# Will this change to a Trainium2 kernel pass its check?

The kernel runs 3 model parts in a row (opt, t5dec, granited) on the 8 cores of one Trainium2 chip. It is written with Tile and Bass and kept as a source tree under src/, which a build step joins into one file. The check builds it, runs it in the instruction-level simulator with the race detector on, and compares the outputs with a reference. The source before the change passes.

## The change

~~~diff
--- a/src/common/own.py
+++ b/src/common/own.py
@@ -2,7 +2,7 @@
 from src.common.matmul import chain_now
 from src.common.names import ACT, ALU, AX, BF16, CORES, F32, P
 from src.common.weave import TURN, Pe, Wait
-SCATTER, GATHER = (9.0, 6.5), (8.5, 6.0)
+SCATTER, GATHER = (11.0, 6.5), (10.5, 6.0)
 SUMMED, SCALED, TURNED = 4.2, 2.6, 1.0
 def collect(kit, part, x, chain, bias=None, on_pe=False, tag="x"):
     nc = kit.nc
--- a/src/common/stream.py
+++ b/src/common/stream.py
@@ -2,8 +2,8 @@
 from src.common.names import BF16, P
 from src.common.weave import At, Until
 RUN = 512
-DEPTH = (2, 6)
-RATE, DELAY = 0.2, 3.0
+DEPTH = (4, 6)
+RATE, DELAY = 0.24, 3.0
 class Load:
     def __init__(self, key, shape, parts, uses=1, run=None):
         self.key, self.shape, self.parts, self.uses, self.run = key, shape, parts, uses, run
--- a/src/opt/attention.py
+++ b/src/opt/attention.py
@@ -2,7 +2,7 @@
 from src.common.matmul import partial_rows, project
 from src.common.names import ALU, BF16, P
 from src.common.weave import TURN, Pe, Wait
-from src.opt.config import COLS
+from src.opt.config import COLS, RANKS
 def projections(kit, state, stream, layer, chunk, every):
     nc = kit.nc
     at = slice(chunk * P, (chunk + 1) * P)
@@ -34,7 +34,7 @@
 def attention(kit, state, stream, layer, chunk, every):
     q = yield from projections(kit, state, stream, layer, chunk, every)
     bias = state.cols[:, 2, layer, :]
-    mixed = yield from attend(kit, chunk, q, state.k, lambda b: state.v[:, b, :], (chunk + 1) * P, chunk * P, bias)
+    mixed = yield from attend(kit, RANKS[layer, 0][chunk], q, state.k, lambda b: state.v[:, b, :], (chunk + 1) * P, chunk * P, bias)
     w = stream.get("opt", layer, "o")
     part = yield from partial_rows(kit, lambda k: mixed[:, k, :], [w[:, 0, :], w[:, 1, :]])
     stream.done("opt", layer, "o")
--- a/src/opt/config.py
+++ b/src/opt/config.py
@@ -16,5 +16,6 @@
     "opt_b_up": (None, MESH),
     "opt_w_down": (None, MESH, None),
 }
+RANKS = {(0, 0): (0, 1, 2), (0, 1): (3, 4, 6), (1, 0): (5, 7, 9), (1, 1): (8, 10, 11)}
 VECTORS = ("g_a", "b_a", "b_o", "g_m", "b_m", "b_down")
 
--- a/src/opt/mlp.py
+++ b/src/opt/mlp.py
@@ -1,39 +1,42 @@
-from src.common.layout import BLOCKS, tokens_of
-from src.common.matmul import WIDE, chain, partial_rows, turn_columns
+from src.common.layout import SEG
+from src.common.matmul import WIDE, chain_now, partial_rows, project, turn_columns
 from src.common.names import ACT, ALU, BF16, P
-from src.common.weave import Rank, Wait
-from src.opt.config import CHUNKS, HIDDEN, LAYERS
-def mlp(kit, state, stream, layer, chunk, every):
+from src.common.weave import Wait
+from src.opt.config import HIDDEN
+LOADS = 4
+def mlp(kit, state, stream, layer, every):
     nc = kit.nc
-    yield from stream.need(*(("opt", layer, n, i) for n in ("up", "down") for i in range(4)))
-    up = [stream.get("opt", layer, "up", i) for i in range(4)]
+    key = lambda name, i: ("opt", layer, name, i)
     yield from kit.claim("hid")
+    yield from kit.claim("acc", 2)
     hid = kit.tile([P, HIDDEN], BF16, "hid")
-    for n in range(0, HIDDEN, WIDE):
-        yield from kit.claim("acc")
-        acc = kit.arena.acc([P, WIDE])
-        pairs = [(tokens_of(every[:], j), up[j % 8 // 2][:, j % 2, j // 8, n : n + WIDE]) for j in range(BLOCKS)]
-        pairs.append((state.pick[:, layer, :], state.up_bias[:, n : n + WIDE]))
-        yield from chain(kit, acc[:], pairs)
+    accs = [kit.arena.acc([P, WIDE]) for _ in range(HIDDEN // WIDE)]
+    for i in range(LOADS):
+        yield from stream.need(key("up", i))
+        up = stream.get(*key("up", i))
+        block = lambda n: lambda j: up[:, j % 2, j // SEG, n * WIDE : (n + 1) * WIDE]
+        order = [h * SEG + g for g in (2 * i, 2 * i + 1) for h in range(2)]
+        outs = [(acc[:], block(n), True) for n, acc in enumerate(accs)]
+        yield from project(kit, every, outs, None, order, i == 0, False)
+        stream.done(*key("up", i))
+    for n, acc in enumerate(accs):
+        at = slice(n * WIDE, (n + 1) * WIDE)
+        chain_now(kit, acc[:], [(state.pick[:, layer, :], state.up_bias[:, at])], opens=False)
         if kit.pick(WIDE) == "act":
-            nc.scalar.activation(hid[:, n : n + WIDE], acc[:], ACT.Relu)
+            nc.scalar.activation(hid[:, at], acc[:], ACT.Relu)
         else:
-            nc.vector.tensor_scalar(hid[:, n : n + WIDE], acc[:], 0.0, None, ALU.max)
-        kit.release("acc")
-    for i in range(4):
-        stream.done("opt", layer, "up", i)
+            nc.vector.tensor_scalar(hid[:, at], acc[:], 0.0, None, ALU.max)
+    kit.release("acc", 2)
     yield Wait(1.6)
     yield from kit.claim("hidT")
     turned = yield from turn_columns(kit, hid[:], HIDDEN // P, "hidT")
     kit.release("hid")
     yield Wait(1.6)
-    if layer == LAYERS - 1:
-        yield Rank(chunk + CHUNKS)
-    down = [stream.get("opt", layer, "down", i) for i in range(4)]
+    yield from stream.need(*(key("down", i) for i in range(LOADS)))
+    down = [stream.get(*key("down", i)) for i in range(LOADS)]
     part = yield from partial_rows(kit, lambda k: turned[:, k, :], [down[k // 2][:, k % 2, :] for k in range(HIDDEN // P)])
-    for i in range(4):
-        stream.done("opt", layer, "down", i)
+    for i in range(LOADS):
+        stream.done(*key("down", i))
     kit.release("hidT")
-    yield Rank(chunk)
     return part
 
--- a/src/opt/plan.py
+++ b/src/opt/plan.py
@@ -1,11 +1,15 @@
 from src.common.layout import plain_rows, weight_rows
 from src.common.stream import fine
 from src.opt.config import CHUNKS
-def loads(ins, layer):
+def attention_loads(ins, layer):
+    w = lambda name: ins[f"opt_w_{name}"][layer]
+    key = lambda name: ("opt", layer, name)
+    out = [fine(key(name), weight_rows(w(name)), CHUNKS) for name in "qkv"]
+    return out + [fine(key("o"), plain_rows(w("o")), CHUNKS)]
+def mlp_loads(ins, layer):
     w = lambda name: ins[f"opt_w_{name}"][layer]
     key = lambda *name: ("opt", layer, *name)
-    out = [fine(key(name), weight_rows(w(name)), CHUNKS) for name in "qkv"]
-    out.append(fine(key("o"), plain_rows(w("o")), CHUNKS))
+    out = []
     for i in range(4):
         out.append(fine(key("up", i), weight_rows(w("up"))[:, 2 * i : 2 * i + 2], CHUNKS))
     for i in range(4):
--- a/src/opt/stages.py
+++ b/src/opt/stages.py
@@ -1,9 +1,9 @@
 from src.common import own
 from src.common.layout import FEATS
 from src.common.names import BF16, F32, P
-from src.common.weave import Until
+from src.common.weave import Rank, Until
 from src.opt.attention import attention
-from src.opt.config import CHUNKS, EPS, LAYERS
+from src.opt.config import CHUNKS, EPS, LAYERS, RANKS
 from src.opt.mlp import mlp
 def chunk(kit, state, stream, c, out, results):
     vector = state.vector
@@ -11,12 +11,14 @@
     h = yield from own.layer_norm(kit, state.xs[c], sums, vector("g_a", 0), vector("b_a", 0), EPS, first=True)
     every = yield from own.share(kit, h, c)
     for layer in range(LAYERS):
+        yield Rank(RANKS[layer, 0][c])
         yield Until(lambda: state.keyed >= layer * CHUNKS + c)
         part = yield from attention(kit, state, stream, layer, c, every)
         x, sums = yield from own.collect(kit, part, state.xs[c], c, vector("b_o", layer))
         h = yield from own.layer_norm(kit, x, sums, vector("g_m", layer), vector("b_m", layer), EPS)
         every = yield from own.share(kit, h, c)
-        part = yield from mlp(kit, state, stream, layer, c, every)
+        yield Rank(RANKS[layer, 1][c])
+        part = yield from mlp(kit, state, stream, layer, every)
         if layer + 1 == LAYERS:
             results["down"] = results.get("down", 0) + 1
         x, sums = yield from own.collect(kit, part, x, c, vector("b_down", layer))
--- a/src/schedule.py
+++ b/src/schedule.py
@@ -16,6 +16,10 @@
 from src.t5dec import memory
 from src.t5dec import plan as t5_plan
 from src.t5dec import stages as t5
+def loads(ins):
+    out = opt_plan.attention_loads(ins, 0) + opt_plan.mlp_loads(ins, 0) + opt_plan.attention_loads(ins, 1)
+    out += t5_plan.memory_loads(ins) + opt_plan.mlp_loads(ins, 1)
+    return out + t5_plan.loads(ins) + granite_plan.loads(ins)
 def later(act, when):
     yield Wait(when)
     act()
@@ -25,7 +29,7 @@
 def run(tc, stack, ins, outs):
     kit = Kit(tc, stack)
     stream = kit.stream = Stream(kit)
-    stream.add(opt_plan.loads(ins, 0) + t5_plan.memory_loads(ins) + opt_plan.loads(ins, 1) + t5_plan.loads(ins) + granite_plan.loads(ins))
+    stream.add(loads(ins))
     first = OptState(kit, ins)
     kit.exchange = Exchange(kit, stack, outs[0].shape[0] + outs[1].shape[0])
     small = kit.nc.gpsimd
@@ -42,8 +46,8 @@
             weave.add(later(finish, when), -3)
         for c in range(CHUNKS):
             weave.add(opt.chunk(kit, first, stream, c, outs[0], given), c)
-        weave.add(memory.prepare(kit, second.memory, stream), -1)
-        weave.add(t5.decoder(kit, second, stream, given, outs[1], given), 3)
+        weave.add(memory.prepare(kit, second.memory, stream), 7.5)
+        weave.add(t5.decoder(kit, second, stream, given, outs[1], given), 12)
         for i in range(GRANITE_LAYERS):
             weave.add(turn_keys(kit, stream, i, third), 20 + i)
         weave.add(more_slots(stream, given), -4)
--- a/src/t5dec/attention.py
+++ b/src/t5dec/attention.py
@@ -28,7 +28,7 @@
     yield Wait(0.8)
     turned = yield from turn_columns(kit, rows[:], 4, "rows")
     yield Wait(0.8)
-    mixed = yield from attend(kit, 3, turned[:, 0:2, :], turned[:, 2:4, :], lambda b: values[:], P, 0)
+    mixed = yield from attend(kit, 12, turned[:, 0:2, :], turned[:, 2:4, :], lambda b: values[:], P, 0)
     return (yield from _output(kit, stream, "o", mixed))
 def cross_attention(kit, stream, every, memory):
     yield from stream.need(("t5", "cq"), ("t5", "co"))
@@ -43,6 +43,6 @@
     yield Wait(0.7)
     turned = yield from turn_columns(kit, rows[:], 2, "q")
     yield Wait(0.6)
-    mixed = yield from attend(kit, 3, turned[:], memory.keys[:], lambda b: memory.values[:, b, :], MEMORY)
+    mixed = yield from attend(kit, 12, turned[:], memory.keys[:], lambda b: memory.values[:, b, :], MEMORY)
     return (yield from _output(kit, stream, "co", mixed))
 
~~~

## Review

The diff makes src/opt/mlp.py claim "acc" twice at once and hold both accumulators across stream.need, and it changes DEPTH and adds ranks. Which lines of src/common claim, release, open or rank these resources?

~~~text
$ grep -rnE 'claim\(|release\(|DEPTH|Rank|\.acc\(|def |every_slots|more_slots' src/common
src/common/gates.py:5:def _times_sigmoid(kit, out, x, z, other, scale):
src/common/gates.py:12:def gelu_gate(kit, out, gate, up):
src/common/gates.py:22:def silu_gate(kit, out, gate, up, scale, tag):
src/common/kit.py:7:    def __init__(self, tc, stack):
src/common/kit.py:17:    def tile(self, shape, dtype, tag):
src/common/kit.py:19:    def after(self, later, earlier):
src/common/kit.py:22:    def phase(self, ins, us):
src/common/kit.py:26:    def flush(self, ins):
src/common/kit.py:29:    def claim(self, tag, count=1):
src/common/kit.py:33:    def release(self, tag, count=1):
src/common/kit.py:35:    def pick(self, size):
src/common/kit.py:40:    def copy(self, out, in_):
src/common/kit.py:47:    def transpose(self, out, in_):
src/common/arena.py:7:def _place(**tags):
src/common/arena.py:12:def _share(tag, over, size, bufs, skip=0):
src/common/arena.py:45:    def __init__(self, tc, stack):
src/common/arena.py:49:    def tile(self, shape, dtype, tag):
src/common/arena.py:52:    def _bank(self, name, place, shape, dtype):
src/common/arena.py:55:    def acc(self, shape, dtype=F32):
src/common/arena.py:57:    def att(self, shape, dtype=F32):
src/common/arena.py:59:    def turn(self, shape, dtype=BF16):
src/common/stream.py:5:DEPTH = (2, 6)
src/common/stream.py:8:    def __init__(self, key, shape, parts, uses=1, run=None):
src/common/stream.py:12:    def size(self):
src/common/stream.py:17:def whole(key, view, uses=1):
src/common/stream.py:21:def fine(key, view, uses=1):
src/common/stream.py:31:def empty(key, shape, uses=1):
src/common/stream.py:34:    def __init__(self, kit):
src/common/stream.py:41:    def add(self, loads):
src/common/stream.py:45:    def pump(self, always=False):
src/common/stream.py:59:    def _open(self, one, at):
src/common/stream.py:66:    def _start(self, one, select, view, us):
src/common/stream.py:69:        depth = DEPTH[self.windows]
src/common/stream.py:78:    def window(self, us, behind):
src/common/stream.py:82:    def force(self):
src/common/stream.py:84:    def loaded(self, *key):
src/common/stream.py:87:    def need(self, *keys):
src/common/stream.py:91:    def get(self, *key):
src/common/stream.py:94:    def done(self, *key):
src/common/stream.py:100:    def give(self, slots):
(99 lines in all)
~~~

The lines show DEPTH indexed by self.windows at src/common/stream.py:69 and the accumulator opener at src/common/arena.py:55; the list stopped at 40 of 99 lines, so the claim and Rank users are still open. How does src/common/stream.py place a load and order its transfer?

~~~text
$ cat -n src/common/stream.py | sed -n '1,80p'
1	from src.common.arena import SLOT, SLOTS
2	from src.common.names import BF16, P
3	from src.common.weave import At, Until
4	RUN = 512
5	DEPTH = (2, 6)
6	RATE, DELAY = 0.2, 3.0
7	class Load:
8	    def __init__(self, key, shape, parts, uses=1, run=None):
9	        self.key, self.shape, self.parts, self.uses, self.run = key, shape, parts, uses, run
10	        self.tile, self.slot, self.arrives, self.started = None, None, 0.0, 0
11	    @property
12	    def size(self):
13	        size = 1
14	        for n in self.shape:
15	            size *= n
16	        return size
17	def whole(key, view, uses=1):
18	    half = view.shape[1] // 2
19	    parts = [(lambda t, s=s: t[:, s], view[:, s]) for s in (slice(0, half), slice(half, view.shape[1])) if s.start < s.stop]
20	    return Load(key, list(view.shape[1:]), parts, uses)
21	def fine(key, view, uses=1):
22	    a, rest = view.shape[1], list(view.shape[2:])
23	    cut = RUN // 2
24	    if len(rest) == 2 and rest[1] == cut:
25	        parts = [(lambda t, h=h: t[:, :, h], view[:, :, h]) for h in range(rest[0])]
26	    else:
27	        names = " ".join(f"d{i}" for i in range(len(rest)))
28	        fold = lambda t, i: t[:, i].rearrange(f"p {names} -> p ({names})").rearrange("p (n c) -> p n c", c=cut)
29	        parts = [(lambda t, i=i: fold(t, i), fold(view, i)) for i in range(a)]
30	    return Load(key, [a, *rest], parts, uses, RUN)
31	def empty(key, shape, uses=1):
32	    return Load(key, shape, [], uses)
33	class Stream:
34	    def __init__(self, kit):
35	        self.kit = kit
36	        self.loads, self.by_key, self.next = [], {}, 0
37	        self.free = list(range(SLOTS))
38	        self.queued = 0.0
39	        self.windows, self.close, self.behind = False, 0.0, None
40	        self.recent = []
41	    def add(self, loads):
42	        for one in loads:
43	            self.by_key[one.key] = one
44	            self.loads.append(one)
45	    def pump(self, always=False):
46	        while self.next < len(self.loads):
47	            one = self.loads[self.next]
48	            if one.tile is None:
49	                if not self.free:
50	                    return
51	                self._open(one, self.free.pop(0))
52	            if one.started < len(one.parts):
53	                us = 2e-6 * P * one.size / len(one.parts) / RATE
54	                if self.windows and not always and max(self.queued, self.kit.weave.now) + us > self.close:
55	                    return
56	                self._start(one, *one.parts[one.started], us)
57	            if one.started == len(one.parts):
58	                self.next += 1
59	    def _open(self, one, at):
60	        size = one.size
61	        assert 2 * size <= SLOT, one.key
62	        names = [f"d{i}" for i in range(len(one.shape))]
63	        slot = self.kit.tile([P, SLOT // 2], BF16, f"w{at}")
64	        one.slot = at
65	        one.tile = slot[:, 0:size].rearrange(f"p ({' '.join(names)}) -> p {' '.join(names)}", **dict(zip(names, one.shape)))
66	    def _start(self, one, select, view, us):
67	        how = dict(max_dma_last_dim=one.run) if one.run else {}
68	        ins = self.kit.nc.sync.dma_start(out=select(one.tile), in_=view, **how)
69	        depth = DEPTH[self.windows]
70	        if len(self.recent) >= depth:
71	            self.kit.after(ins, self.recent[-depth])
72	        self.recent.append(ins)
73	        if self.behind is not None:
74	            self.kit.after(ins, self.behind)
75	        one.started += 1
76	        self.queued = max(self.queued, self.kit.weave.now) + us
77	        one.arrives = self.queued + DELAY
78	    def window(self, us, behind):
79	        if self.windows:
80	            self.close, self.behind = self.kit.weave.now + us, behind
~~~

The listed definition at src/common/arena.py:55 names the acc opener that the changed mlp now calls for both halves. How many acc banks exist, where do they lie, and which tags share bytes with hid, hidT or the stream slots?

~~~text
$ cat -n src/common/arena.py | sed -n '1,62p'
1	from src.common.names import BF16, F32, P
2	KB = 1024
3	SLOT = 8 * KB
4	SLOTS = 13
5	PLAN = {}
6	_at = 0
7	def _place(**tags):
8	    global _at
9	    for tag, (size, bufs) in tags.items():
10	        PLAN[tag] = (_at, size, bufs)
11	        _at += size * bufs
12	def _share(tag, over, size, bufs, skip=0):
13	    PLAN[tag] = (PLAN[over][0] + skip, size, bufs)
14	_place(**{f"w{i}": (SLOT, 1) for i in range(SLOTS)})
15	_place(every=(4 * KB, 3), recv=(4 * KB, 3), every32=(KB, 1), recv32=(KB, 1))
16	LATE_SLOTS = range(SLOTS, SLOTS + 4)
17	_share(f"w{SLOTS}", "every", SLOT, 1, 4 * KB)
18	_share(f"w{SLOTS + 1}", "recv", SLOT, 1, 4 * KB)
19	_place(part=(4 * KB, 2))
20	_place(opt_early=(2 * KB, 1), opt_late=(4 * KB, 1), opt_up_bias=(2 * KB, 1))
21	_share(f"w{SLOTS + 2}", "opt_early", SLOT, 1)
22	_place(opt_k=(1536, 1), opt_v=(1536, 1), x=(KB, 5))
23	_share(f"w{SLOTS + 3}", "opt_k", SLOT, 1)
24	_place(x_late=(KB, 2), mid=(KB, 3), half=(512, 6), rows=(KB, 2), q=(512, 3), mixed=(512, 2))
25	_place(prob=(2 * KB, 2), turn=(2 * KB, 2), hid=(2 * KB, 2), hidT=(2 * KB, 3))
26	_share("prob_small", "prob", 768, 5)
27	_share("turn_small", "turn", 768, 5)
28	_place(col=(64, 24))
29	_place(t5_vectors=(1536, 1))
30	_place(mem_keys=(4 * KB, 1), mem_values=(4 * KB, 1))
31	_place(gate=(2 * KB, 3))
32	_share("raw_late", "mem_keys", 4 * KB, 1)
33	_share("raw_early", "mem_values", 2 * KB, 1)
34	_share("raw_granite", "gate", 3 * KB, 1)
35	_share("raw_t5", "gate", 1536, 1, 3 * KB)
36	_share("x_raw", "gate", 1536, 1, 4 * KB + 512)
37	_share("mem_turned", "gate", 4 * KB, 1)
38	_share("row32", "gate", KB, 6)
39	_share("own32", "x_late", 512, 10)
40	_share("wide32", "part", 2 * KB, 3)
41	TOTAL = _at
42	BANK = 2 * KB
43	ACC, ATT, TURNS = (0, 4), (4, 2), (6, 2)
44	class Arena:
45	    def __init__(self, tc, stack):
46	        self.const = stack.enter_context(tc.sbuf_pool(name="const", bufs=1))
47	        self.bytes = stack.enter_context(tc.sbuf_pool(name="arena", bufs=1))
48	        self.banks = stack.enter_context(tc.psum_pool(name="banks", bufs=1))
49	    def tile(self, shape, dtype, tag):
50	        at, size, bufs = PLAN[tag]
51	        return self.bytes.tile(shape, dtype, name=tag, tag=tag, bufs=bufs, offset=at)
52	    def _bank(self, name, place, shape, dtype):
53	        first, count = place
54	        return self.banks.tile(shape, dtype, name=name, tag=name, bufs=count, offset=first * BANK)
55	    def acc(self, shape, dtype=F32):
56	        return self._bank("acc", ACC, shape, dtype)
57	    def att(self, shape, dtype=F32):
58	        return self._bank("att", ATT, shape, dtype)
59	    def turn(self, shape, dtype=BF16):
60	        return self._bank("turn", TURNS, shape, dtype)
~~~

src/common/arena.py:43 gives acc four banks and att and turn two each; line 40 puts wide32 over part, 37 puts mem_turned over gate, 21 puts a late slot over opt_early and what follows it, and 23 puts one over opt_k, opt_v and the x tiles. Src/common/arena.py:50-51 places by tag with bufs. What limits do Kit.claim and release apply, and what do pick and after order?

~~~text
$ cat -n src/common/kit.py | sed -n '1,60p'
1	from concourse import mybir
2	from src.common.arena import ACC, ATT, PLAN, Arena
3	from src.common.consts import Consts
4	from src.common.names import ACT
5	from src.common.weave import Until, Weave
6	class Kit:
7	    def __init__(self, tc, stack):
8	        self.tc, self.nc = tc, tc.nc
9	        self.weave = Weave()
10	        self.nc.scalar.preload_act_table_set("natural_log_exp_and_others")
11	        self.arena = Arena(tc, stack)
12	        self.const = Consts(self.nc, self.arena.const)
13	        self.exchange = self.stream = None
14	        self.pending = []
15	        self.busy = {"act": 0.0, "dve": 0.0}
16	        self.left = {"acc": ACC[1], "att": ATT[1]} | {tag: PLAN[tag][2] for tag in ("hid", "hidT", "prob", "prob_small")}
17	    def tile(self, shape, dtype, tag):
18	        return self.arena.tile(shape, dtype, tag)
19	    def after(self, later, earlier):
20	        how = mybir.DependencyInfo(mybir.DependencyClass.Sync, mybir.DependencyReason.DATA)
21	        self.tc.add_manual_dep(later.ins, earlier.ins.name, how, reason="queue policy")
22	    def phase(self, ins, us):
23	        self.stream.window(us, ins)
24	        if self.pending:
25	            self.pending.pop(0)(ins)
26	    def flush(self, ins):
27	        while self.pending:
28	            self.pending.pop(0)(ins)
29	    def claim(self, tag, count=1):
30	        if self.left[tag] < count:
31	            yield Until(lambda: self.left[tag] >= count)
32	        self.left[tag] -= count
33	    def release(self, tag, count=1):
34	        self.left[tag] += count
35	    def pick(self, size):
36	        cost = {"act": 0.19 + size / 1200, "dve": 0.08 + size / 960}
37	        name = min(cost, key=lambda e: self.busy[e] + cost[e])
38	        self.busy[name] += cost[name]
39	        return name
40	    def copy(self, out, in_):
41	        size = 1
42	        for n in in_.shape[1:]:
43	            size *= n
44	        if self.pick(size) == "act":
45	            return self.nc.scalar.activation(out, in_, ACT.Copy)
46	        return self.nc.vector.tensor_copy(out, in_)
47	    def transpose(self, out, in_):
48	        rows = in_.shape[0]
49	        return self.nc.tensor.transpose(out, in_, self.const.ident[0:rows, 0:rows])
~~~

src/common/kit.py:16 and 29-32 count claims: hid has 2, hidT 3, acc 4, prob 2 and a claim waits by Until before subtracting. The changed mlp imports chain_now and project and drops chain. How do the functions of src/common/matmul.py order start and stop flags, claim acc, and what do their opens and closes arguments mean?

~~~text
$ cat -n src/common/matmul.py | sed -n '1,80p'
1	from src.common.layout import BLOCKS, tokens_of
2	from src.common.names import BF16, P, WIDTH
3	from src.common.weave import COLUMN, TURN, Pe
4	WIDE = 512
5	QUANTUM = 2.2
6	def chain_now(kit, view, pairs, opens=True, closes=True):
7	    last = len(pairs) - 1
8	    for i, (lhs, rhs) in enumerate(pairs):
9	        kit.nc.tensor.matmul(view, lhsT=lhs, rhs=rhs, start=opens and i == 0, stop=closes and i == last, skip_group_check=True)
10	def chain(kit, view, pairs, opens=True):
11	    size = 1
12	    for n in view.shape[1:]:
13	        size *= n
14	    step = max(1, round(QUANTUM / (size * COLUMN)))
15	    for at in range(0, len(pairs), step):
16	        end = min(at + step, len(pairs))
17	        chain_now(kit, view, pairs[at:end], opens and at == 0, end == len(pairs))
18	        yield Pe((end - at) * size * COLUMN)
19	def project(kit, every, outs, phase=None, order=range(BLOCKS), first=True, last=True):
20	    width = sum(view.shape[1] for view, _, _ in outs)
21	    step = max(1, round(QUANTUM / (width * COLUMN)))
22	    for at in range(0, len(order), step):
23	        end = min(at + step, len(order))
24	        for i in range(at, end):
25	            j = order[i]
26	            for view, weights, opens in outs:
27	                ends = dict(start=opens and first and i == 0, stop=last and i == len(order) - 1)
28	                ins = kit.nc.tensor.matmul(view, lhsT=tokens_of(every[:], j), rhs=weights(j), skip_group_check=True, **ends)
29	                if phase:
30	                    kit.phase(ins, phase)
31	                    phase = None
32	        yield Pe((end - at) * width * COLUMN)
33	def partial_rows(kit, lhs, weights):
34	    part = kit.tile([P, WIDTH], BF16, "part")
35	    for n in range(0, WIDTH, WIDE):
36	        yield from kit.claim("acc")
37	        acc = kit.arena.acc([P, WIDE])
38	        yield from chain(kit, acc[:], [(lhs(k), w[:, n : n + WIDE]) for k, w in enumerate(weights)])
39	        kit.copy(part[:, n : n + WIDE], acc[:])
40	        kit.release("acc")
41	    return part
42	def turn_columns(kit, rows, count, tag):
43	    out = kit.tile([P, count, P], BF16, tag)
44	    for at in range(0, count, 8):
45	        n = min(8, count - at)
46	        turn = kit.arena.turn([P, n, P])
47	        for i in range(n):
48	            kit.transpose(turn[:, i, :], rows[:, (at + i) * P : (at + i + 1) * P])
49	        half = (n + 1) // 2 if n > 4 else n
50	        for a in range(0, n, half):
51	            b = min(a + half, n)
52	            kit.copy(out[:, at + a : at + b, :], turn[:, a:b, :])
53	        yield Pe(n * TURN)
54	    return out
~~~

In src/common/matmul.py:19-32 and 6-9, project starts once and leaves stop off with last False, and chain_now then closes it; partial_rows claims a further acc at line 36. Three hazards open: acc held by two chunks against slots held by a third, three every buffers rotated in a new chunk order, and exchange counts. How does src/common/own.py, named in the diff, allocate every and order share and collect?

~~~text
$ cat -n src/common/own.py | sed -n '1,80p'
1	from src.common.layout import FEATS, OWN
2	from src.common.matmul import chain_now
3	from src.common.names import ACT, ALU, AX, BF16, CORES, F32, P
4	from src.common.weave import TURN, Pe, Wait
5	SCATTER, GATHER = (9.0, 6.5), (8.5, 6.0)
6	SUMMED, SCALED, TURNED = 4.2, 2.6, 1.0
7	def collect(kit, part, x, chain, bias=None, on_pe=False, tag="x"):
8	    nc = kit.nc
9	    if bias is not None:
10	        nc.gpsimd.tensor_tensor(x[:], x[:], bias, ALU.add)
11	    recv = kit.exchange.scatter(chain, part)
12	    yield Wait(SCATTER[kit.stream.windows])
13	    if on_pe:
14	        total = kit.arena.turn([P, FEATS], F32)
15	        chain_now(kit, total[:], [(kit.const.ident[:], recv[:, r, :]) for r in range(CORES)])
16	    else:
17	        total = kit.tile([P, FEATS], F32, "mid")
18	        nc.vector.tensor_tensor(total[:], recv[:, 0, :], recv[:, 1, :], ALU.add)
19	        for r in range(2, CORES):
20	            nc.vector.tensor_tensor(total[:], total[:], recv[:, r, :], ALU.add)
21	    new = kit.tile([P, FEATS], F32, tag)
22	    sums = kit.tile([P, 2], F32, "col")
23	    nc.vector.scalar_tensor_tensor(new[:], total[:], 1.0, x[:], ALU.mult, ALU.add, accum_out=sums[:, 0:1])
24	    return new, sums
25	def inverse_root(kit, view, eps, tag="col"):
26	    log = kit.tile(list(view.shape), F32, tag)
27	    kit.nc.scalar.activation(log[:], view, ACT.Ln, bias=kit.const.column(eps))
28	    root = kit.tile(list(view.shape), F32, tag)
29	    kit.nc.scalar.activation(root[:], log[:], ACT.Exp, scale=-0.5)
30	    return root
31	def means(kit, x, sums, first):
32	    nc = kit.nc
33	    if first:
34	        nc.vector.reduce_sum(sums[:, 0:1], x[:], axis=AX.X)
35	    square = kit.tile([P, FEATS], BF16, "half")
36	    nc.scalar.activation(square[:], x[:], ACT.Square, accum_out=sums[:, 1:2])
37	    yield Wait(1.0 if first else SUMMED)
38	    stats = kit.arena.turn([P, 2], F32)
39	    lhs = kit.const.token_mean[:].rearrange("p t g -> p (t g)")
40	    nc.tensor.matmul(stats[:], lhsT=lhs, rhs=sums[:], start=True, stop=True)
41	    return stats
42	def layer_norm(kit, x, sums, gain, bias, eps, first=False):
43	    nc = kit.nc
44	    stats = yield from means(kit, x, sums, first)
45	    got = kit.tile([P, 2], F32, "col")
46	    nc.vector.tensor_copy(got[:], stats[:])
47	    spread = kit.tile([P, 1], F32, "col")
48	    nc.vector.scalar_tensor_tensor(spread[:], got[:, 0:1], got[:, 0:1], got[:, 1:2], ALU.mult, ALU.subtract, reverse1=True)
49	    rstd = inverse_root(kit, spread[:], eps)
50	    mid = kit.tile([P, FEATS], F32, "mid")
51	    nc.vector.scalar_tensor_tensor(mid[:], x[:], got[:, 0:1], gain, ALU.subtract, ALU.mult)
52	    h = kit.tile([P, FEATS], BF16, "half")
53	    nc.vector.scalar_tensor_tensor(h[:], mid[:], rstd[:, 0:1], bias, ALU.mult, ALU.add)
54	    yield Wait(SCALED)
55	    return h
56	def rms_norm(kit, x, sums, gain, eps, first=False):
57	    stats = yield from means(kit, x, sums, first)
58	    rstd = inverse_root(kit, stats[:, 1:2], eps)
59	    h = kit.tile([P, FEATS], BF16, "half")
60	    kit.nc.vector.scalar_tensor_tensor(h[:], x[:], rstd[:, 0:1], gain, ALU.mult, ALU.mult)
61	    yield Wait(SCALED)
62	    return h
63	def share(kit, h, chain):
64	    turn = kit.arena.turn([P, 2, P])
65	    for half in range(2):
66	        kit.transpose(turn[:, half, :], h[:, half:FEATS:2])
67	    mine = kit.tile([P, FEATS], BF16, "half")
68	    kit.copy(mine[:].rearrange("q (t h g) -> q h t g", t=OWN, h=2), turn[:].rearrange("q h (t g) -> q h t g", t=OWN))
69	    yield Pe(2 * TURN)
70	    every = kit.exchange.gather(chain, mine)
71	    yield Wait(GATHER[kit.stream.windows] + TURNED)
72	    return every
73	def publish(kit, y, out, at):
74	    def send(ins):
75	        rows = kit.exchange.gather_rows(y, at, ins)
76	        kit.pending.append(lambda ins: kit.after(kit.nc.sync.dma_start(out=out, in_=rows), ins))
77	    kit.pending.append(send)
~~~

src/common/own.py:11 and 70 pass the chain to exchange.scatter and exchange.gather, and line 21 takes a new tile of the tag given, x by default, which has five buffers. Whether every may be rotated past a waiting chunk is still open. How does src/common/exchange.py, by its likely path, allocate every and recv and count semaphores when the chunk order changes?

~~~text
$ cat -n src/common/exchange.py | sed -n '1,80p'
1	from src.common.layout import FEATS
2	from src.common.names import BF16, CORES, GROUPS, P
3	SEMS = 56
4	CHAINS = 3
5	SMALL = 512
6	class Exchange:
7	    def __init__(self, kit, stack, rows):
8	        self.kit = kit
9	        self.every = [kit.tile([P, CORES, FEATS], BF16, "every") for _ in range(CHAINS)]
10	        self.recv = [kit.tile([P, CORES, FEATS], BF16, "recv") for _ in range(CHAINS)]
11	        self.every32 = kit.tile([P, CORES, SMALL // CORES], BF16, "every32")
12	        self.recv32 = kit.tile([P, CORES, SMALL // CORES], BF16, "recv32")
13	        self.rows = kit.nc.dram_tensor("gathered_rows", [rows, CORES * FEATS], BF16)
14	        tiles = [*self.every, *self.recv, self.every32, self.recv32]
15	        outs = [tile[:] for tile in tiles] + [self.rows[:, :]]
16	        self.cc = stack.enter_context(kit.tc.collective(replica_groups=GROUPS, shared_outs=outs, sems=SEMS))
17	        self.used = 0
18	    def _send(self, out, in_, **word):
19	        sem = self.cc.sems[self.used]
20	        self.used += 1
21	        inc = self.cc.remote_dma_broadcast_einops(out, in_, remote_sem=sem, **word)
22	        self.cc.wait_inc(sem, inc, acquire=[out])
23	    def scatter(self, chain, part):
24	        recv = self.recv[chain]
25	        self._send(recv[:], part[:], rearrange="R (S t) (g f) -> S (t g) R f", sizes=dict(t=16, g=8, f=256))
26	        return recv
27	    def gather(self, chain, mine):
28	        every = self.every[chain]
29	        self._send(every[:], mine[:], repeat="R p c -> S p R c")
30	        return every
31	    def scatter32(self, part):
32	        self._send(self.recv32[:], part[:], rearrange="R p (S c) -> S p R c")
33	        return self.recv32
34	    def gather32(self, mine):
35	        self._send(self.every32[:], mine[:], repeat="R p c -> S p R c")
36	        return self.every32
37	    def gather_rows(self, y, at, behind):
38	        rows = self.rows[at : at + P, :]
39	        self._send(rows, y[:], repeat="R (t g) f -> S (R t) (g f)", sizes=dict(t=16, g=8))
40	        self.kit.after(self.cc.last_trigger, behind)
41	        return rows
~~~

src/common/exchange.py:23-30 takes every and recv by fixed chain, and lines 18-22 give each send its own semaphore, so rank order neither rotates every nor lets another send's count reach a wait. The acc and slot cycle stays open. How does src/schedule.py, changed in the diff, add tasks, give late slots and pass given?

~~~text
$ cat -n src/schedule.py | sed -n '1,75p'
1	from src.common.arena import LATE_SLOTS
2	from src.common.exchange import Exchange
3	from src.common.kit import Kit
4	from src.common.names import ENGINE
5	from src.common.stream import Stream
6	from src.common.weave import Until, Wait
7	from src.granited import plan as granite_plan
8	from src.granited import stages as granite
9	from src.granited.cache import turn_keys
10	from src.granited.config import LAYERS as GRANITE_LAYERS
11	from src.granited.state import GraniteState
12	from src.opt import plan as opt_plan
13	from src.opt import stages as opt
14	from src.opt.config import CHUNKS
15	from src.opt.state import OptState
16	from src.t5dec import memory
17	from src.t5dec import plan as t5_plan
18	from src.t5dec import stages as t5
19	def later(act, when):
20	    yield Wait(when)
21	    act()
22	def more_slots(stream, given):
23	    yield Until(lambda: given.get("done") == CHUNKS)
24	    stream.give(LATE_SLOTS)
25	def run(tc, stack, ins, outs):
26	    kit = Kit(tc, stack)
27	    stream = kit.stream = Stream(kit)
28	    stream.add(opt_plan.loads(ins, 0) + t5_plan.memory_loads(ins) + opt_plan.loads(ins, 1) + t5_plan.loads(ins) + granite_plan.loads(ins))
29	    first = OptState(kit, ins)
30	    kit.exchange = Exchange(kit, stack, outs[0].shape[0] + outs[1].shape[0])
31	    small = kit.nc.gpsimd
32	    first.load_rest(kit.nc.scalar)
33	    second = t5.T5State(kit, ins, small)
34	    third = GraniteState(kit, ins, small)
35	    stream.pump()
36	    given = {}
37	    weave = kit.weave
38	    weave.stuck = stream.force
39	    with tc.manual_schedule(engines={ENGINE.PE, ENGINE.Activation, ENGINE.DVE, ENGINE.SP}):
40	        first.begin()
41	        for finish, when in ((first.finish, 12.0), (second.finish, 25.0), (third.finish, 30.0)):
42	            weave.add(later(finish, when), -3)
43	        for c in range(CHUNKS):
44	            weave.add(opt.chunk(kit, first, stream, c, outs[0], given), c)
45	        weave.add(memory.prepare(kit, second.memory, stream), -1)
46	        weave.add(t5.decoder(kit, second, stream, given, outs[1], given), 3)
47	        for i in range(GRANITE_LAYERS):
48	            weave.add(turn_keys(kit, stream, i, third), 20 + i)
49	        weave.add(more_slots(stream, given), -4)
50	        weave.add(granite.decode(kit, third, stream, given, outs[2]), -2)
51	        weave.run()
52	    print(f"weave: {weave.now:.0f} us, PE idle {weave.idle:.0f}")
~~~

The matmul lines yield Pe, the kit lines Until and the own.py lines Pe and Wait; src/common/stream.py imports At and Until, the diff yields Rank, and src/schedule.py imports Until and Wait from the same module. How does src/common/weave.py choose the next task, treat Rank values above the task number, and react when every task waits?

~~~text
$ cat -n src/common/weave.py | sed -n '1,80p'
1	COLUMN = 1 / 1950
2	TURN = 0.07
3	class Pe:
4	    def __init__(self, us):
5	        self.us = us
6	class Wait:
7	    def __init__(self, us):
8	        self.us = us
9	class At:
10	    def __init__(self, us):
11	        self.us = us
12	class Rank:
13	    def __init__(self, rank):
14	        self.rank = rank
15	class Until:
16	    def __init__(self, test):
17	        self.test = test
18	class Task:
19	    def __init__(self, stage, rank):
20	        self.stage, self.rank, self.ready, self.test = stage, rank, 0.0, None
21	class Weave:
22	    def __init__(self):
23	        self.now, self.tasks, self.idle = 0.0, [], 0.0
24	        self.stuck = None
25	    def add(self, stage, rank):
26	        task = Task(stage, rank)
27	        task.ready = self.now
28	        self.tasks.append(task)
29	    def _next(self):
30	        free = [t for t in self.tasks if t.test is None or t.test()]
31	        if not free and self.stuck:
32	            self.stuck()
33	            free = [t for t in self.tasks if t.test is None or t.test()]
34	        assert free, "every stage waits for another"
35	        ready = [t for t in free if t.ready <= self.now]
36	        if ready:
37	            return min(ready, key=lambda t: t.rank)
38	        first = min(free, key=lambda t: (t.ready, t.rank))
39	        self.idle += first.ready - self.now
40	        self.now = first.ready
41	        return first
42	    def run(self):
43	        while self.tasks:
44	            task = self._next()
45	            task.test = None
46	            try:
47	                said = next(task.stage)
48	            except StopIteration:
49	                self.tasks.remove(task)
50	                continue
51	            if isinstance(said, Pe):
52	                self.now += said.us
53	            elif isinstance(said, Wait):
54	                task.ready = self.now + said.us
55	            elif isinstance(said, At):
56	                task.ready = said.us
57	            elif isinstance(said, Rank):
58	                task.rank = said.rank
59	            else:
60	                task.test = said.test
~~~

src/common/weave.py:29-37 picks the lowest ready rank, calls stream.force once when stuck, then asserts; src/schedule.py:38 sets this hook. Open: acc holders against slots, one keys buffer across layers, attend's rank. Where over src/ are claims, Rank, keyed and the T5 loads set?

~~~text
$ grep -rnE 'Rank\(|def attend|def memory_loads|keyed|kit\.claim\(|SEG =|(in|out|\+=).*(whole|fine|empty)\(|append\((whole|fine|empty)|return .*(whole|fine|empty)\(|^MEMORY =|"opt_k"' src
src/common/arena.py:23:_share(f"w{SLOTS + 3}", "opt_k", SLOT, 1)
src/common/layout.py:2:SEG = 8
src/common/matmul.py:36:        yield from kit.claim("acc")
src/common/heads.py:26:    yield from kit.claim("prob" + small)
src/common/heads.py:27:    yield from kit.claim(place, banks)
src/common/heads.py:45:def attend(kit, rank, q, k, values, width, causal_at=None, bias=None):
src/common/heads.py:46:    yield from kit.claim("acc")
src/t5dec/config.py:5:MEMORY = 1024
src/t5dec/mlp.py:18:    yield from kit.claim("hid")
src/t5dec/mlp.py:20:    yield from kit.claim("acc", 4)
src/t5dec/mlp.py:35:    yield from kit.claim("hidT")
src/t5dec/plan.py:5:def memory_loads(ins):
src/t5dec/plan.py:6:    out = [fine(("t5", n), weight_rows(ins[f"t5dec_w_{n}"]), MEMORY_LOADS) for n in ("ck", "cv")]
src/t5dec/plan.py:8:    return out + [fine(("t5", "memory", i), rows[i]) for i in range(MEMORY_LOADS)]
src/t5dec/plan.py:11:    out = [whole(("t5", n), weight_rows(w(n))) for n in "qkv"]
src/t5dec/plan.py:12:    out.append(whole(("t5", "o"), plain_rows(w("o"))))
src/t5dec/plan.py:13:    out.append(whole(("t5", "cq"), weight_rows(w("cq"))))
src/t5dec/plan.py:14:    out.append(whole(("t5", "co"), plain_rows(w("co"))))
src/t5dec/plan.py:17:            out.append(whole(("t5", n, i), weight_rows(w(n))[:, a:b]))
src/t5dec/plan.py:19:        out.append(whole(("t5", "down", i), plain_rows(w("down"))[:, a:b]))
src/t5dec/memory.py:26:    yield from kit.claim("acc")
src/t5dec/attention.py:16:    yield from kit.claim("acc", 2)
src/t5dec/attention.py:36:    yield from kit.claim("acc")
src/opt/stages.py:14:        yield Until(lambda: state.keyed >= layer * CHUNKS + c)
src/opt/mlp.py:10:    yield from kit.claim("hid")
src/opt/mlp.py:13:        yield from kit.claim("acc")
src/opt/mlp.py:26:    yield from kit.claim("hidT")
src/opt/mlp.py:31:        yield Rank(chunk + CHUNKS)
src/opt/mlp.py:37:    yield Rank(chunk)
src/opt/state.py:15:        self.k = kit.tile([P, 2, CHUNKS * P], BF16, "opt_k")
src/opt/state.py:17:        self.keyed = 0
src/opt/plan.py:7:    out = [fine(key(name), weight_rows(w(name)), CHUNKS) for name in "qkv"]
src/opt/plan.py:8:    out.append(fine(key("o"), plain_rows(w("o")), CHUNKS))
src/opt/plan.py:10:        out.append(fine(key("up", i), weight_rows(w("up"))[:, 2 * i : 2 * i + 2], CHUNKS))
src/opt/plan.py:12:        out.append(fine(key("down", i), plain_rows(w("down"))[:, 2 * i : 2 * i + 2], CHUNKS))
src/opt/attention.py:11:    yield from kit.claim("acc", 2)
src/opt/attention.py:30:    state.keyed += 1
src/granited/plan.py:11:        out.append(whole(key("past"), past("k")))
src/granited/plan.py:12:        out.append(empty(key("keys"), [BATCH, P]))
src/granited/plan.py:13:        out.append(whole(key("q"), weight_rows(w("q"))))
(44 lines in all)
~~~

src/common/heads.py:45-46 is where attend claims acc, and 26-27 claim prob and banks; SEG is 8 in src/common/layout.py:2. opt_k is one tile at src/opt/state.py:15 for both layers, so layer 1 may overwrite keys. What does attend do with its rank, and what does it hold when it waits?

~~~text
$ cat -n src/common/heads.py | sed -n '1,75p'
1	from src.common.matmul import turn_columns
2	from src.common.names import BF16, P
3	from src.common.softmax import divide, weigh
4	from src.common.weave import COLUMN, Pe, Until, Wait
5	HEAD = 64
6	HEADS = 4
7	SCALE = 0.125
8	WEIGHED, DIVIDED = 1.6, 1.0
9	BANK = 512
10	def _scores(kit, place, q, k, rows, pair, width, causal_at):
11	    nc, views = kit.nc, []
12	    for at in range(0, width, BANK):
13	        n = min(BANK, width - at)
14	        s = getattr(kit.arena, place)([P, n])
15	        nc.tensor.matmul(s[:], lhsT=q[rows, pair, :], rhs=k[rows, pair, at : at + n], start=True, stop=causal_at is None)
16	        if causal_at is not None:
17	            nc.tensor.matmul(s[:, causal_at:n], lhsT=kit.const.ident[:], rhs=kit.const.causal[:], start=False, stop=True)
18	        views.append(s[:])
19	    return views
20	def _head(kit, head, q, k, values, mix, width, causal_at, finished):
21	    pair, hp = divmod(head, 2)
22	    rows = slice(hp * HEAD, (hp + 1) * HEAD)
23	    banks, blocks = -(-width // BANK), width // P
24	    small = "_small" if width <= 3 * P else ""
25	    place = "acc" if banks > 1 and hp else "att"
26	    yield from kit.claim("prob" + small)
27	    yield from kit.claim(place, banks)
28	    views = _scores(kit, place, q, k, rows, pair, width, causal_at)
29	    prob = kit.tile([P, width], BF16, "prob" + small)
30	    sums = weigh(kit, views, SCALE, prob[:])
31	    yield Pe((width + P) * COLUMN)
32	    yield Wait(WEIGHED + width / 450)
33	    kit.release(place, banks)
34	    divide(kit, prob[:], sums)
35	    yield Wait(DIVIDED + width / 2000)
36	    turned = yield from turn_columns(kit, prob[:], blocks, "turn" + small)
37	    yield Wait(0.8 + width / 1000)
38	    for b in range(blocks):
39	        ends = dict(start=b == 0, stop=b == blocks - 1)
40	        at = head * HEAD
41	        kit.nc.tensor.matmul(mix[rows, pair, :], lhsT=values(b)[:, at : at + HEAD], rhs=turned[:, b, :], **ends)
42	    kit.release("prob" + small)
43	    finished.append(head)
44	    yield Pe(width * COLUMN)
45	def attend(kit, rank, q, k, values, width, causal_at=None, bias=None):
46	    yield from kit.claim("acc")
47	    mix = kit.arena.acc([P, 2, P])
48	    finished = []
49	    for head in range(HEADS):
50	        kit.weave.add(_head(kit, head, q, k, values, mix, width, causal_at, finished), rank + head / 10)
51	    yield Until(lambda: len(finished) == HEADS)
52	    mixed = kit.tile([P, 2, P], BF16, "mixed")
53	    for pair in range(2):
54	        if bias is None:
55	            kit.copy(mixed[:, pair, :], mix[:, pair, :])
56	        else:
57	            kit.nc.vector.tensor_scalar_add(mixed[:, pair, :], mix[:, pair, :], bias[:, pair : pair + 1])
58	    kit.release("acc")
59	    yield Wait(1.3)
60	    return mixed
~~~

In src/common/heads.py:50 rank orders the heads; mix is counted by the claim at line 46 and read after the Until at line 51, and layer 1 waits for state.keyed (src/opt/stages.py:14), which does not count the reads of attend. A new hazard: two acc tiles now live across stream waits while src/common/arena.py:43 and 52-56 name four bufs under one tag, and claim only counts. Does the library's page say whether a new tile takes a free buffer or the next in rotation?

~~~text
$ grep -rnE 'round.robin|rotat(e|es|ing|ion)|least recently|oldest (tile|buffer|slot)|free (buffer|slot)|next_slot|slot_idx|% (self\.)?bufs|release[sd]? (of |by |when )|last (access|use|reader)' docs
(library or docs, not printed)
~~~

The page docs/trainium-docs/programming-models/02-tile.md, line 48, says that tiles placed by offset may overlap and that Tile still adds the waits for a first write; the lines did not show whether a new tile takes a free or the next slot, so that stays open. Which result does the check print for the changed kernel?

## Verdict

1. The change splits up projections by load, holds two acc tiles through stream.need, reorders ranks and loads, and sets DEPTH to (4, 6).
2. Arithmetic: SEG is 8, so order covers the sixteen blocks once; project starts each bank once (src/common/matmul.py:27) and the bias matmul stops it. This closes wrong sums.
3. Exchange: src/common/exchange.py:18-30 uses fixed tiles per chain and one semaphore per send, so another send's count cannot meet a wait. Every is read before part is sent.
4. Stream: DEPTH alters only the extra dependency at src/common/stream.py:69-71; a slot is still taken from the free list.
5. Acc against slots: two chunks may hold all four banks (src/common/arena.py:43) while up loads need slots. Layer 0 likely fits 12 loads in 13 slots. The memory loads precede the MLP loads of layer 1 and rank 7.5 precedes 8, so they likely drain. Open, as src/t5dec/memory.py was not read.
6. opt_k serves both layers (src/opt/state.py:15); keyed does not prove the last attend read it, but rank 2 precedes rank 5 and exchanges lie between. Likely safe, open.
7. The heaviest risk is a long-held acc bank reused by slot rotation, since claim only counts (src/common/kit.py:29-34). The slot choice was not read. The unchanged attend holds mix through waits likewise, which closes nothing but makes a failure less likely. The open risks weigh less than the closed ones: it likely passes.

Forecast: passes.

## The check

~~~text
tile_stack_opt_t5dec_granited.py: 35 modules, 1529 lines
Relative error of output 0 in the simulator: 5.101e-03
Relative error of output 1 in the simulator: 6.587e-03
Relative error of output 2 in the simulator: 7.464e-03
1 passed
~~~

## What the pass rests on

The check passed with relative errors of 5.101e-03, 6.587e-03 and 7.464e-03, so the acc banks held through stream.need did not clash. The slot choice was left open before. Which lines in lib/concourse decide which slot a new tile takes, and what does an excess of live tiles give?

~~~text
$ grep -rnE 'tile slot|free slot|slot.*(release|free|oldest|reuse)|waiting for.*release|released' lib/concourse
(library or docs, not printed)
~~~

lib/concourse/tile_rust.pyi line 752 speaks of free slots in a scheduling frame; those lines did not show the excess case. With the claim of two banks taken away from src/opt/mlp.py, does another task open a fifth live acc tile, and what does the build print?

The claim of two acc slots in src/opt/mlp.py guards the four PSUM banks of src/common/arena.py:43. The changed mlp opens two accumulators and keeps them through stream.need for all four up loads. Without the claim and its release, kit.left does not see those banks, so another chunk, attend or memory likely opens a fifth acc tile while the earlier accumulations still need later matmuls. In the manual PE order, that tile's first write stands ahead of the matmuls that would free a slot, so the build should deadlock.

~~~diff
--- a/src/opt/mlp.py
+++ b/src/opt/mlp.py
@@ -8,7 +8,6 @@
     nc = kit.nc
     key = lambda name, i: ("opt", layer, name, i)
     yield from kit.claim("hid")
-    yield from kit.claim("acc", 2)
     hid = kit.tile([P, HIDDEN], BF16, "hid")
     accs = [kit.arena.acc([P, WIDE]) for _ in range(HIDDEN // WIDE)]
     for i in range(LOADS):
@@ -26,7 +25,6 @@
             nc.scalar.activation(hid[:, at], acc[:], ACT.Relu)
         else:
             nc.vector.tensor_scalar(hid[:, at], acc[:], 0.0, None, ALU.max)
-    kit.release("acc", 2)
     yield Wait(1.6)
     yield from kit.claim("hidT")
     turned = yield from turn_columns(kit, hid[:], HIDDEN // P, "hidT")
~~~

Likely a deadlock: Tile's scheduler should refuse the kernel at the build, with core 0 waiting for a tile slot of acc, because more than four acc tiles would be live in the manual PE order.

~~~text
tile_stack_opt_t5dec_granited.py: 35 modules, 1527 lines
E   concourse.bass_interp.DeadlockException: Deadlock detected!
E   Tile acc_2200 (needed by I-2201, InstMatmult from src/t5dec/memory.py:33) is waiting for a slot of tag 'acc' (without tag= or offset=, a tile's tag is its name) of pool 'banks' (bufs=4); all of that tag's slots are held by acc_1927, acc_1928, acc_2134, acc_2135.
E   Tile w8_2440 (needed by I-2441, InstDMACopy from src/common/stream.py:68) is waiting for a slot of tag 'w8' (without tag= or offset=, a tile's tag is its name) of pool 'arena' (bufs=1); all of that tag's slots are held by w8_1432.
E   If the tiles on a line above must be live at the same time, raise bufs= for their tag or give some of them another tag.
E   If tiles on the same bytes must be live at the same time, give one of them other bytes, for example with offset= or a larger ring window.
Core 0 deadlocked waiting for tile slot acc_2200 (space=PSUM, bytes=262144, tag=Some("acc_banks_102")) in I-2201
Core 0 deadlocked waiting for tile slot w8_2440 (space=SB, bytes=1048576, tag=Some("w8_arena_99")) in I-2441
(cores stuck: [0]; every core's waits and its program are in check.log)
1 failed
~~~

## Why

The changed src/opt/mlp.py opens two acc tiles and keeps them through stream.need for the four up loads, while src/common/arena.py gives acc four banks. Its claim of two takes them out of kit.left, so a task whose claim finds too few left waits. Without that claim and its release, Tile's scheduler refused the kernel at the build: acc_2200, needed by a matmul at src/t5dec/memory.py:33, waited while acc_1927, acc_1928, acc_2134 and acc_2135 held all four slots; w8_2440 waited as well. With the claim the changed kernel passed. The runs do not isolate the new ranks, the load order, DEPTH or the reuse of opt_k across layers. To carry away: in these runs the kernel held where the OPT MLP claimed its acc tiles from the four banks, and failed where it opened them unclaimed.

Read before the verdict: src/common/stream.py:1-80, src/common/arena.py:1-62, src/common/kit.py:1-60, src/common/matmul.py:1-80, src/common/own.py:1-80, src/common/exchange.py:1-80, src/schedule.py:1-75, src/common/weave.py:1-80, src/common/heads.py:1-75.
